# Will this change to a Trainium2 kernel pass its check?

The kernel runs 3 model parts in a row (gte, moonl, ernie) on the 8 cores of one Trainium2 chip. It is written with Tile and Bass and kept as a source tree under src/, which a build step joins into one file. The check builds it, runs it in the instruction-level simulator with the race detector on, and compares the outputs with a reference. The source before the change passes.

## The change

~~~diff
--- a/src/common/consts.py
+++ b/src/common/consts.py
@@ -20,7 +20,7 @@
     table = np.stack(mats, axis=1).astype(ml_dtypes.bfloat16)
     src = nc.inline_tensor(np.ascontiguousarray(table), name="const_matrices")
     mat = kit.sb("mats")
-    nc.sync.dma_start(out=mat[:], in_=src[:, :, :])
+    nc.scalar.dma_start(out=mat[:], in_=src[:, :, :])
     kit.mats = {n: mat[:, i, :] for i, n in enumerate(NAMES)}
     ones = kit.sb("ones")
     nc.vector.memset(ones[:], 1.0)
--- a/src/common/stream.py
+++ b/src/common/stream.py
@@ -5,19 +5,20 @@
     def __init__(self, kit):
         self.kit, self.next = kit, 0
         self.sems = [kit.tc.alloc_semaphore(f"stream{i}") for i in range(RING)]
-    def window(self, name, loads, gate=None):
-        nc, done, counts = self.kit.nc, {}, [0] * RING
+    def window(self, name, loads, gate=None, queue=None):
+        queue, done, counts = queue or self.kit.nc.sync, {}, [0] * RING
         with self.kit.tc.tile_critical(name=name, done=done) as section:
             for tile, view, src in loads:
                 i = self.next % RING
                 if counts[i]:
-                    nc.sync.wait_ge(self.sems[i], counts[i])
-                nc.sync.dma_start(out=view, in_=src).then_inc(self.sems[i], 16)
+                    queue.wait_ge(self.sems[i], counts[i])
+                queue.dma_start(out=view, in_=src).then_inc(self.sems[i], 16)
                 counts[i] += 16
                 done[(self.sems[i], counts[i])] = [tile]
                 self.next += 1
         if gate is not None:
             wait_for(self.kit, section, gate)
+        return section
 def weight(kit, name, parts=1):
     w, src = kit.sb(name), kit.ins[name]
     full, rest = divmod(src.shape[0], P)
--- a/src/ernie/plan.py
+++ b/src/ernie/plan.py
@@ -1,17 +1,17 @@
 from src.common.kit import BF16, F32, P
-from src.common.stages import E_ATT, E_END, E_FFN, E_OUT, E_QKV, G_QKV, M_ATT, M_END, M_FFN
+from src.common.stages import E_ATT, E_END, E_FFN, E_OUT, E_QKV, G_END, G_QKV, M_ATT, M_END, M_FFN
 from src.ernie.config import ALL, COLS, HEADS, KEYS, KV, PAIRS, PAST, SEQS, TILES, WIDTH
 def bufs(buf):
     return [
         buf("ernie_keys", (P, PAIRS, PAST, P), BF16, M_ATT, M_END),
-        buf("ernie_vals", (P, PAIRS, PAST, P), BF16, M_END, E_ATT),
+        buf("ernie_vals", (P, PAIRS, PAST, P), BF16, M_ATT, E_ATT),
         buf("ernie_keys_t", (P, PAIRS, PAST, P), BF16, M_FFN, E_ATT),
         buf("ernie_w_q", (P, TILES, 2048), BF16, M_FFN, E_QKV),
-        buf("ernie_w_k", (P, TILES, 256), BF16, M_FFN, E_QKV),
-        buf("ernie_w_v", (P, TILES, 256), BF16, M_FFN, E_QKV),
+        buf("ernie_w_k", (P, TILES, 256), BF16, G_END, E_QKV),
+        buf("ernie_w_v", (P, TILES, 256), BF16, G_END, E_QKV),
         buf("ernie_w_o", (P, HEADS, WIDTH), BF16, M_END, E_OUT),
-        buf("ernie_w_gate", (P, TILES, 384), BF16, M_END, E_FFN),
-        buf("ernie_w_up", (P, TILES, 384), BF16, M_END, E_FFN),
+        buf("ernie_w_gate", (P, TILES, 384), BF16, M_FFN, E_FFN),
+        buf("ernie_w_up", (P, TILES, 384), BF16, M_FFN, E_FFN),
         buf("ernie_w_down", (P, 3, WIDTH), BF16, M_END, E_FFN),
         buf("ernie_cs_row", (1, 2, 64), BF16, G_QKV, G_QKV),
         buf("ernie_cs_rep", (1, 2, P), BF16, G_QKV, G_QKV),
--- a/src/gte/load.py
+++ b/src/gte/load.py
@@ -2,12 +2,12 @@
 from src.common.transpose import rows_to_columns
 from src.gte.config import TOKENS
 def load_tokens(kit):
-    nc, me = kit.nc, kit.me
+    nc, me = kit.nc, kit.me_sync
     x = kit.ins["gte_x"][:, :].rearrange("(i r) d -> r i d", r=8)
-    nc.scalar.dma_start(out=kit.sb("gte_x_tok")[:], in_=x[me])
+    nc.sync.dma_start(out=kit.sb("gte_x_tok")[:], in_=x[me])
     tok = kit.sb("gte_cs_tok")
     for c, name in enumerate(("gte_cos", "gte_sin")):
-        nc.scalar.dma_start(out=tok[:, c, :], in_=kit.ins[name][:, :].rearrange("(i r) w -> r i w", r=8)[me])
+        nc.sync.dma_start(out=tok[:, c, :], in_=kit.ins[name][:, :].rearrange("(i r) w -> r i w", r=8)[me])
     bias = kit.sb("gte_bias")
     for i, name in enumerate(("gte_b_k", "gte_b_v", "gte_b_q")):
         nc.scalar.dma_start(out=bias[:, i, :], in_=kit.ins[name][:].rearrange("(o d) -> o d", o=1))
--- a/src/gte/plan.py
+++ b/src/gte/plan.py
@@ -1,5 +1,5 @@
 from src.common.kit import BF16, F32, P
-from src.common.stages import E_ATT, E_FFN, G_ATT, G_END, G_FFN, G_OUT, G_QKV, LOAD
+from src.common.stages import G_ATT, G_END, G_FFN, G_OUT, G_QKV, LOAD, M_FFN, M_OUT
 from src.gte.config import HEADS, KEY_TILES, TILES, TOKENS, WIDTH
 FLAT = TILES * TOKENS
 def bufs(buf):
@@ -37,8 +37,8 @@
         buf("gte_part", (P, 8, FLAT), BF16, G_FFN, G_END),
         buf("gte_recv", (P, 8, FLAT), BF16, G_FFN, G_END),
         buf("gte_sum2", (P, TILES, TOKENS), F32, G_END, G_END),
-        buf("gte_y", (P, TILES, TOKENS), BF16, G_END, E_ATT),
-        buf("gte_y_tok", (TOKENS, WIDTH), BF16, E_ATT, E_FFN),
-        buf("gte_y_all", (TOKENS, 8, WIDTH), BF16, E_ATT, E_FFN),
+        buf("gte_y", (P, TILES, TOKENS), BF16, G_END, M_OUT),
+        buf("gte_y_tok", (TOKENS, WIDTH), BF16, M_OUT, M_FFN),
+        buf("gte_y_all", (TOKENS, 8, WIDTH), BF16, M_OUT, M_FFN),
     ]
 
--- a/src/moonl/plan.py
+++ b/src/moonl/plan.py
@@ -6,11 +6,11 @@
     return [
         buf("moonl_w_kv", (P, TILES, 320), BF16, G_ATT, M_QKV),
         buf("moonl_w_q", (P, TILES, 1536), BF16, G_FFN, M_QKV),
-        buf("moonl_w_lift", (P, 2, 2048), BF16, G_FFN, M_QKV),
-        buf("moonl_w_o", (P, TILES, WIDTH), BF16, G_END, M_OUT),
+        buf("moonl_w_lift", (P, 2, 2048), BF16, G_ATT, M_QKV),
+        buf("moonl_w_o", (P, TILES, WIDTH), BF16, G_FFN, M_OUT),
         buf("moonl_w_gate", (P, TILES, 352), BF16, G_END, M_FFN),
         buf("moonl_w_up", (P, TILES, 352), BF16, G_END, M_FFN),
-        buf("moonl_w_down", (P, 3, WIDTH), BF16, M_ATT, M_FFN),
+        buf("moonl_w_down", (P, 3, WIDTH), BF16, G_END, M_FFN),
         buf("moonl_cs_tok", (TOKENS, 2, 16), BF16, G_QKV, G_QKV),
         buf("moonl_cs_rep", (TOKENS, 2, P), BF16, G_QKV, G_QKV),
         buf("moonl_cs", (P, 2, TOKENS), BF16, G_QKV, M_QKV),
--- a/src/schedule.py
+++ b/src/schedule.py
@@ -39,8 +39,8 @@
     kit.me, kit.me_sync = tc.nc.scalar.partition_id(), tc.nc.sync.partition_id()
     stage = Stages(kit)
     stage("gte load", load_consts, gte_load.load_tokens)
+    stage.stream(None, weight(kit, "gte_w_k", 2), weight(kit, "gte_w_v"), weight(kit, "gte_w_q"), queue=tc.nc.scalar)
     kit.tables.switch(EXP_LN)
-    stage.stream(None, weight(kit, "gte_w_k", 2), weight(kit, "gte_w_v"), weight(kit, "gte_w_q"))
     stage("gte prepare", gte_load.prepare)
     stage("gte keys", gte_qkv.keys)
     stage("gte values", gte_qkv.values)
@@ -49,32 +49,34 @@
     stage("vectors", load_vectors)
     stage("prepare", moonl_load.prepare, ernie_load.prepare, moonl_load.clear, moonl_load.load_mask)
     stage("gte attention", gte_attention.attention)
-    stage.stream("gte_attention", weight(kit, "gte_w_o"), *(weight(kit, f"gte_w_{n}") for n in ("gate", "up", "down")), moonl_load.latent_weight(kit))
+    stage.stream("gte_attention", *weights("gte", "o", "gate", "up", "down"), *weights("moonl", "kv", "lift"))
     stage("gte output", gte_output.output)
     stage("gte ffn", gte_ffn.ffn)
-    stage.stream("gte_ffn", *(weight(kit, f"moonl_w_{n}") for n in ("lift", "q")))
+    stage.stream("gte_ffn", *weights("moonl", "q", "o"))
     stage("gte finish", gte_finish.finish)
-    stage.stream("gte_finish", *(weight(kit, f"moonl_w_{n}") for n in ("o", "gate", "up")))
+    stage.stream("gte_finish", *weights("moonl", "gate", "up", "down"), *weights("ernie", "k", "v"))
     stage("moonl latents", moonl_load.repeat_rotary, moonl_qkv.normed, moonl_qkv.latents)
     stage("moonl keys", moonl_qkv.keys)
     stage("moonl values", moonl_qkv.values)
     stage("moonl share", moonl_qkv.share)
     stage("moonl queries", moonl_qkv.queries)
     stage("moonl attention", moonl_attention.attention)
-    stage.stream("moonl_attention", weight(kit, "moonl_w_down"), ernie_load.cache(kit, "ernie_keys", "ernie_k_past"))
+    stage.stream("moonl_attention", "ernie_keys", "ernie_vals")
     stage("moonl output", moonl_output.output)
+    stage("gte send", gte_finish.send)
     stage("moonl ffn", moonl_ffn.ffn)
-    stage.stream("moonl_ffn", *(weight(kit, f"ernie_w_{n}") for n in ("q", "k", "v")))
+    stage.stream("moonl_ffn", *weights("ernie", "q", "gate", "up"))
     stage("ernie keys", ernie_cache.transposes)
     stage("moonl finish", moonl_finish.finish)
-    stage.stream("moonl_finish", ernie_load.cache(kit, "ernie_vals", "ernie_v_past"), *(weight(kit, f"ernie_w_{n}") for n in ("o", "gate", "up", "down")))
+    stage.stream("moonl_finish", *weights("ernie", "o", "down"))
     stage("ernie qkv", ernie_qkv.normed, ernie_qkv.queries_and_keys, ernie_qkv.values)
     stage("ernie attention", ernie_attention.attention)
-    stage("gte send", gte_finish.send)
     stage("moonl send", moonl_finish.send)
     stage("ernie output", ernie_output.output)
     stage("ernie ffn", ernie_ffn.ffn)
     stage("ernie finish", ernie_finish.finish)
+def weights(layer, *names):
+    return [f"{layer}_w_{n}" for n in names]
 def load_vectors(kit):
     kit.vec.load(kit, 3)
 class Stages:
@@ -84,8 +86,14 @@
         with self.kit.nc.named_scope(name.replace(" ", "_")):
             for part in parts:
                 part(self.kit)
-    def stream(self, gate, *loads):
-        flat = [one for group in loads for one in group]
+    def stream(self, gate, *loads, queue=None):
+        flat = []
+        for load in loads:
+            flat += load_of(self.kit, load) if isinstance(load, str) else load
         with self.kit.nc.named_scope(f"stream_{gate}"):
-            self.kit.stream.window(f"stream_{gate}", flat, self.kit.marks.get(gate))
+            return self.kit.stream.window(f"stream_{gate}", flat, self.kit.marks.get(gate), queue)
+def load_of(kit, name):
+    if name in ("ernie_keys", "ernie_vals"):
+        return ernie_load.cache(kit, name, name.replace("keys", "k_past").replace("vals", "v_past"))
+    return weight(kit, name)
 
~~~

## Review

No result has been printed yet; the change moves stream loads, tile lifetimes and queues. This call asks which files exist in src/, so that the placement, semaphore and queue code can be found.

~~~text
$ wc -l src/*
    1 src/NAME
  206 src/build.py
   48 src/common/arena.py
   33 src/common/consts.py
   15 src/common/exchange.py
   37 src/common/ffn.py
   20 src/common/kit.py
   27 src/common/norm.py
   11 src/common/order.py
   15 src/common/project.py
   25 src/common/rope.py
   14 src/common/scratch.py
   20 src/common/softmax.py
    1 src/common/stages.py
   30 src/common/stream.py
   18 src/common/tables.py
   13 src/common/transpose.py
   21 src/common/vectors.py
   46 src/ernie/attention.py
   13 src/ernie/cache.py
   23 src/ernie/config.py
   20 src/ernie/ffn.py
   11 src/ernie/finish.py
   29 src/ernie/load.py
   12 src/ernie/output.py
   40 src/ernie/plan.py
   29 src/ernie/qkv.py
   52 src/gte/attention.py
   16 src/gte/config.py
   11 src/gte/ffn.py
   17 src/gte/finish.py
   17 src/gte/load.py
   17 src/gte/output.py
   43 src/gte/plan.py
   28 src/gte/qkv.py
   11 src/main.py
   48 src/moonl/attention.py
   22 src/moonl/config.py
   11 src/moonl/ffn.py
   13 src/moonl/finish.py
   30 src/moonl/load.py
   19 src/moonl/output.py
   43 src/moonl/plan.py
   64 src/moonl/qkv.py
   90 src/schedule.py
 1330 total
~~~

The list showed 45 files, among them src/common/arena.py and src/common/stream.py, the candidates for placement and stream semaphores. This call asks how arena.py places tiles and what happens when two lifetimes overlap or memory runs short.

~~~text
$ cat -n src/common/arena.py | sed -n '1,48p'
1	import math
2	from typing import NamedTuple
3	from concourse import mybir
4	SBUF_BYTES = 206 * 1024
5	BANK_BYTES = 2048
6	ALIGN = 32
7	class Buf(NamedTuple):
8	    name: str
9	    shape: tuple
10	    dtype: object
11	    born: int
12	    last: int
13	    @property
14	    def bytes(self):
15	        size = math.prod(self.shape[1:]) * mybir.dt.size(self.dtype)
16	        return -(-size // ALIGN) * ALIGN
17	def place(bufs, limit=SBUF_BYTES):
18	    out, done = {}, []
19	    for b in sorted(bufs, key=lambda b: -b.bytes * (b.last - b.born + 1)):
20	        taken = sorted((out[o.name], out[o.name] + o.bytes) for o in done if o.born <= b.last and b.born <= o.last)
21	        at = 0
22	        for low, high in taken:
23	            if at + b.bytes <= low:
24	                break
25	            at = max(at, high)
26	        assert at + b.bytes <= limit, f"no room for {b.name}: {at} + {b.bytes} bytes"
27	        assert b.name not in out, b.name
28	        out[b.name] = at
29	        done.append(b)
30	    return out
31	class Arena:
32	    def __init__(self, tc, stack, bufs):
33	        self.bufs = {b.name: b for b in bufs}
34	        self.offsets = place(bufs)
35	        self.pool = stack.enter_context(tc.sbuf_pool(name="arena", bufs=1))
36	        self.banks = stack.enter_context(tc.psum_pool(name="banks", bufs=1))
37	        self.tiles = {}
38	        self.count = 0
39	    def sb(self, name):
40	        if name not in self.tiles:
41	            b = self.bufs[name]
42	            self.tiles[name] = self.pool.tile(list(b.shape), b.dtype, name=name, offset=self.offsets[name])
43	        return self.tiles[name]
44	    def ps(self, bank, shape, dtype, banks=1):
45	        self.count += 1
46	        size = math.prod(shape[1:]) * mybir.dt.size(dtype)
47	        assert size <= banks * BANK_BYTES and bank + banks <= 8, (bank, shape)
48	        return self.banks.tile(list(shape), dtype, name=f"ps{self.count}", offset=bank * BANK_BYTES)
~~~

The list gave src/common/stream.py 30 lines. This call asks how a window waits, counts its semaphores and takes its gate, and what order of loads weight produces.

~~~text
$ cat -n src/common/stream.py | sed -n '1,30p'
1	from src.common.kit import P
2	from src.common.order import wait_for
3	RING = 8
4	class Stream:
5	    def __init__(self, kit):
6	        self.kit, self.next = kit, 0
7	        self.sems = [kit.tc.alloc_semaphore(f"stream{i}") for i in range(RING)]
8	    def window(self, name, loads, gate=None):
9	        nc, done, counts = self.kit.nc, {}, [0] * RING
10	        with self.kit.tc.tile_critical(name=name, done=done) as section:
11	            for tile, view, src in loads:
12	                i = self.next % RING
13	                if counts[i]:
14	                    nc.sync.wait_ge(self.sems[i], counts[i])
15	                nc.sync.dma_start(out=view, in_=src).then_inc(self.sems[i], 16)
16	                counts[i] += 16
17	                done[(self.sems[i], counts[i])] = [tile]
18	                self.next += 1
19	        if gate is not None:
20	            wait_for(self.kit, section, gate)
21	def weight(kit, name, parts=1):
22	    w, src = kit.sb(name), kit.ins[name]
23	    full, rest = divmod(src.shape[0], P)
24	    loads, width = [], src.shape[1]
25	    for i in range(parts):
26	        low, high = full * i // parts, full * (i + 1) // parts
27	        loads.append((w, w[:, low:high, :width], src[low * P : high * P, :].rearrange("(k p) n -> p k n", p=P)))
28	    if rest:
29	        loads.append((w, w[:rest, full, :width], src[full * P :, :]))
30	    return loads
~~~

The lines showed first-fit placement by lifetime, and windows whose counts restart at 0 on 8 shared semaphores. Among the hazards to decide are placement, semaphore reuse across two queues, and queue order. The arena uses born and last stage numbers for each tile. This call asks what numbers src/common/stages.py gives to the stage names that the change moves between.

~~~text
$ cat -n src/common/stages.py | sed -n '1,1p'
1	(LOAD, G_QKV, G_ATT, G_OUT, G_FFN, G_END, M_QKV, M_ATT, M_OUT, M_FFN, M_END, E_QKV, E_ATT, E_OUT, E_FFN, E_END) = range(16)
~~~

The changed gte/plan.py ends gte_y at M_OUT. This call asks for all lifetimes and sizes in the unchanged gte plan.

~~~text
$ cat -n src/gte/plan.py | sed -n '1,43p'
1	from src.common.kit import BF16, F32, P
2	from src.common.stages import E_ATT, E_FFN, G_ATT, G_END, G_FFN, G_OUT, G_QKV, LOAD
3	from src.gte.config import HEADS, KEY_TILES, TILES, TOKENS, WIDTH
4	FLAT = TILES * TOKENS
5	def bufs(buf):
6	    weights = [buf(f"gte_w_{w}", (P, TILES, WIDTH), BF16, *((G_ATT, G_OUT) if w == "o" else (LOAD, G_QKV))) for w in ("k", "v", "q", "o")]
7	    weights += [buf(f"gte_w_{w}", (P, TILES, 384), BF16, G_ATT, G_FFN) for w in ("gate", "up")]
8	    weights += [buf("gte_w_down", (P, 3, WIDTH), BF16, G_ATT, G_FFN)]
9	    return weights + [
10	        buf("gte_x_tok", (TOKENS, WIDTH), BF16, LOAD, G_QKV),
11	        buf("gte_cs_tok", (TOKENS, 2, 32), BF16, LOAD, G_QKV),
12	        buf("gte_cs_rep", (TOKENS, 2, P), BF16, LOAD, G_QKV),
13	        buf("gte_cs", (P, 2, TOKENS), BF16, LOAD, G_QKV),
14	        buf("gte_bias", (1, 3, WIDTH), BF16, LOAD, G_QKV),
15	        buf("gte_x", (P, TILES, TOKENS), BF16, LOAD, G_OUT),
16	        buf("gte_raw_k", (P, TILES, TOKENS), BF16, G_QKV, G_QKV),
17	        buf("gte_raw_q", (P, TILES, TOKENS), BF16, G_QKV, G_QKV),
18	        buf("gte_one", (P, FLAT), F32, G_QKV, G_QKV),
19	        buf("gte_two", (P, FLAT), F32, G_QKV, G_QKV),
20	        buf("gte_k", (P, FLAT), BF16, G_QKV, G_ATT),
21	        buf("gte_v", (TOKENS, WIDTH), BF16, G_QKV, G_ATT),
22	        buf("gte_q", (P, TILES, 2, TOKENS), BF16, LOAD, G_ATT),
23	        buf("gte_k_all", (P, 8, FLAT), BF16, LOAD, G_ATT),
24	        buf("gte_k_tiles", (P, TILES, KEY_TILES, P), BF16, G_ATT, G_ATT),
25	        buf("gte_v_all", (P, KEY_TILES, WIDTH), BF16, LOAD, G_ATT),
26	        buf("gte_max", (TOKENS, HEADS), F32, G_ATT, G_ATT),
27	        buf("gte_diag", (TOKENS, HEADS, TOKENS), BF16, G_ATT, G_ATT),
28	        buf("gte_p", (P, 2 * KEY_TILES, FLAT), BF16, G_ATT, G_ATT),
29	        buf("gte_inv0", (P, 3, TOKENS), F32, G_ATT, G_ATT),
30	        buf("gte_inv1", (P, 3, TOKENS), F32, G_ATT, G_ATT),
31	        buf("gte_mix", (P, TILES, TOKENS), BF16, G_ATT, G_OUT),
32	        buf("gte_sum1", (P, TILES, TOKENS), F32, G_OUT, G_OUT),
33	        buf("gte_x1", (P, TILES, TOKENS), F32, G_OUT, G_END),
34	        buf("gte_x1_half", (P, FLAT), BF16, G_OUT, G_FFN),
35	        buf("gte_x1_all", (P, 8, FLAT), BF16, G_ATT, G_FFN),
36	        buf("gte_hid", (P, 3, 640), BF16, G_FFN, G_FFN),
37	        buf("gte_part", (P, 8, FLAT), BF16, G_FFN, G_END),
38	        buf("gte_recv", (P, 8, FLAT), BF16, G_FFN, G_END),
39	        buf("gte_sum2", (P, TILES, TOKENS), F32, G_END, G_END),
40	        buf("gte_y", (P, TILES, TOKENS), BF16, G_END, E_ATT),
41	        buf("gte_y_tok", (TOKENS, WIDTH), BF16, E_ATT, E_FFN),
42	        buf("gte_y_all", (TOKENS, 8, WIDTH), BF16, E_ATT, E_FFN),
43	    ]
~~~

The change brings moonl_w_lift, moonl_w_o and moonl_w_down forward. This call asks for all lifetimes and sizes in the unchanged moonl plan.

~~~text
$ cat -n src/moonl/plan.py | sed -n '1,43p'
1	from src.common.kit import BF16, F32, P
2	from src.common.stages import E_ATT, E_END, E_FFN, G_ATT, G_END, G_FFN, G_QKV, M_ATT, M_END, M_FFN, M_OUT, M_QKV
3	from src.moonl.config import KEY_TILES, TILES, TOKENS, WIDTH
4	FLAT = TILES * TOKENS
5	def bufs(buf):
6	    return [
7	        buf("moonl_w_kv", (P, TILES, 320), BF16, G_ATT, M_QKV),
8	        buf("moonl_w_q", (P, TILES, 1536), BF16, G_FFN, M_QKV),
9	        buf("moonl_w_lift", (P, 2, 2048), BF16, G_FFN, M_QKV),
10	        buf("moonl_w_o", (P, TILES, WIDTH), BF16, G_END, M_OUT),
11	        buf("moonl_w_gate", (P, TILES, 352), BF16, G_END, M_FFN),
12	        buf("moonl_w_up", (P, TILES, 352), BF16, G_END, M_FFN),
13	        buf("moonl_w_down", (P, 3, WIDTH), BF16, M_ATT, M_FFN),
14	        buf("moonl_cs_tok", (TOKENS, 2, 16), BF16, G_QKV, G_QKV),
15	        buf("moonl_cs_rep", (TOKENS, 2, P), BF16, G_QKV, G_QKV),
16	        buf("moonl_cs", (P, 2, TOKENS), BF16, G_QKV, M_QKV),
17	        buf("moonl_h", (P, TILES, TOKENS), BF16, M_QKV, M_QKV),
18	        buf("moonl_lat", (P, 2, TOKENS), BF16, M_QKV, M_QKV),
19	        buf("moonl_raw_k", (P, 1, TOKENS), BF16, M_QKV, M_QKV),
20	        buf("moonl_raw_q", (64, TILES, TOKENS), BF16, M_QKV, M_QKV),
21	        buf("moonl_k", (P, TILES + 1, TOKENS), BF16, G_QKV, M_ATT),
22	        buf("moonl_v", (TOKENS, WIDTH), BF16, M_QKV, M_ATT),
23	        buf("moonl_q", (P, TILES, 2, TOKENS), BF16, G_QKV, M_ATT),
24	        buf("moonl_q_rot", (P, TILES, 2, TOKENS), BF16, G_QKV, M_ATT),
25	        buf("moonl_k_all", (P, 8, FLAT + TOKENS), BF16, M_QKV, M_ATT),
26	        buf("moonl_v_all", (P, KEY_TILES, WIDTH), BF16, M_QKV, M_ATT),
27	        buf("moonl_k_tiles", (P, TILES + 1, KEY_TILES, P), BF16, G_QKV, M_ATT),
28	        buf("moonl_max", (P, TILES), F32, M_ATT, M_ATT),
29	        buf("moonl_diag", (P, TILES, P), BF16, M_ATT, M_ATT),
30	        buf("moonl_p", (P, TILES, 320), BF16, M_ATT, M_ATT),
31	        buf("moonl_inv0", (P, 4, TOKENS), F32, M_ATT, M_ATT),
32	        buf("moonl_inv1", (P, 4, TOKENS), F32, M_ATT, M_ATT),
33	        buf("moonl_mix", (P, TILES, TOKENS), BF16, M_ATT, M_OUT),
34	        buf("moonl_x1", (P, TILES, TOKENS), F32, M_OUT, M_END),
35	        buf("moonl_h2", (P, FLAT), BF16, M_OUT, M_FFN),
36	        buf("moonl_h2_all", (P, 8, FLAT), BF16, M_ATT, M_FFN),
37	        buf("moonl_hid", (P, 3, 512), BF16, M_FFN, M_FFN),
38	        buf("moonl_part", (P, 8, FLAT), BF16, M_FFN, M_END),
39	        buf("moonl_recv", (P, 8, FLAT), BF16, M_FFN, M_END),
40	        buf("moonl_y", (P, TILES, TOKENS), BF16, M_END, E_END),
41	        buf("moonl_y_tok", (TOKENS, WIDTH), BF16, E_ATT, E_FFN),
42	        buf("moonl_y_all", (TOKENS, 8, WIDTH), BF16, E_ATT, E_FFN),
43	    ]
~~~

The windows are built with tile_critical and a done map. This call asks where docs/ states the done and clearing rules.

~~~text
$ grep -rnE 'done=|done`|critical.*(clear|semaphore|reset|engine)|(clear|reset).*critical' docs
(library or docs, not printed)
~~~

With parts=1 the weight function gives one load per weight and a second for a remainder; gte_w_k is loaded in 2 parts. The tile sizes rest on constants such as TOKENS, KEY_TILES and TILES. This call asks for their values in the configs.

~~~text
$ grep -rnE '^(TOKENS|KEY_TILES|TILES|WIDTH|HEADS|KEYS|PAIRS|PAST|SEQS|COLS|ALL|[A-Z_, ]+) = ' src
src/main.py:3:EIGHT = ("core_a", "core_b", "hbm")
src/gte/config.py:3:TOKENS = 80
src/gte/config.py:4:WIDTH = 768
src/gte/config.py:5:TILES = 6
src/gte/config.py:6:HEADS = 12
src/gte/config.py:7:KEY_TILES = 5
src/gte/config.py:8:SCALE = 0.125
src/gte/config.py:9:EPS = 1e-5
src/gte/plan.py:4:FLAT = TILES * TOKENS
src/gte/attention.py:4:GROUP = 3
src/gte/attention.py:5:SHARE = 3
src/ernie/config.py:3:SEQS = 3
src/ernie/config.py:4:ALL = 24
src/ernie/config.py:5:TILES = 8
src/ernie/config.py:6:HEADS = 16
src/ernie/config.py:7:KV = 2
src/ernie/config.py:8:GROUP = 8
src/ernie/config.py:9:PAST = 11
src/ernie/config.py:10:KEYS = PAST + 1
src/ernie/config.py:11:PAIRS = SEQS * KV
src/ernie/config.py:12:COLS = PAIRS * GROUP
src/ernie/config.py:13:HALF = KEYS // 2
src/ernie/config.py:14:SCALE = 0.088388348
src/ernie/config.py:15:EPS = 1e-6
src/ernie/config.py:16:WIDTH = 1024
src/ernie/load.py:5:HIDDEN = -(2.0**100)
src/moonl/config.py:3:TOKENS = 64
src/moonl/config.py:4:FIRST = 16
src/moonl/config.py:5:TILES = 8
src/moonl/config.py:6:OF_GTE = 6
src/moonl/config.py:7:HEADS = 16
src/moonl/config.py:8:NOPE, ROPE = 64, 32
src/moonl/config.py:9:LATENT = 256
src/moonl/config.py:10:KEY_TILES = 4
src/moonl/config.py:11:SCALE = 0.132680694
src/moonl/config.py:12:EPS = 1e-6
src/moonl/config.py:13:WIDTH = 1024
src/moonl/plan.py:4:FLAT = TILES * TOKENS
src/moonl/attention.py:4:SHARE = 4
src/moonl/attention.py:5:UNITS = []
(60 lines in all)
~~~

Among what the grep pointed to for sections and done values are 02-tile.md lines 118 to 160; the configs gave sizes. In the changed kernel the largest stage is M_FFN, below 180000 of 210944 bytes. This call asks how shared semaphores in several sections are ordered.

~~~text
$ cat -n docs/trainium-docs/programming-models/02-tile.md | sed -n '116,166p'
(library or docs, not printed)
~~~

Lines 147 to 157 of 02-tile.md, in other words, for sections with done=: values count from the entry, so a semaphore listed there may be shared by several sections. Tile raises the body's own wait_ge by what that semaphore has already reached, and holds an increment back as long as an earlier section still owes it some of its count. The change places a gather to gte_y_all between moonl output and moonl ffn. This call asks how exchange.py sends, on which engine, and what protects the receiving tile.

~~~text
$ grep -rnE . src/common/exchange.py
1:from src.common.kit import CORES
2:GROUPS = [list(range(CORES))]
3:def exchange(kit, moves):
4:    with kit.tc.collective(replica_groups=GROUPS, shared_outs=[m[1] for m in moves], sems=len(moves)) as cc:
5:        incs = []
6:        for (kind, out, src, pattern, sizes), sem in zip(moves, cc.sems):
7:            incs.append(cc.remote_dma_broadcast_einops(out, src, remote_sem=sem, sizes=sizes, **{kind: pattern}))
8:        for (_, out, _, _, _), sem, inc in zip(moves, cc.sems, incs):
9:            cc.wait_inc(sem, inc, acquire=[out])
10:def gather(out, src):
11:    return ("repeat", out, src, "R p f -> S p R f", None)
12:def gather_rows(out, src, groups):
13:    return ("repeat", out, src, "R (j i) f -> S (R i) j f", {"j": groups})
14:def scatter(out, src):
15:    return ("rearrange", out, src, "R p S f -> S p R f", None)
~~~

Exchange uses a collective with remote DMAs. The gte send stage will run straight after moonl output, and gte_y now ends at M_OUT. This call asks what moonl/output.py does with banks, tiles and the exchange.

~~~text
$ grep -rnE . src/moonl/output.py
1:from src.common.exchange import exchange, gather
2:from src.common.kit import Act, Alu, P
3:from src.common.norm import inverse_rms, scale_tile
4:from src.common.project import project
5:from src.moonl.config import EPS, FIRST, OF_GTE, TILES, TOKENS, WIDTH
6:def output(kit):
7:    nc, w, mix, x = kit.nc, kit.sb("moonl_w_o"), kit.sb("moonl_mix"), kit.sb("gte_y")
8:    ps = kit.ps(0, [P, TILES, TOKENS])
9:    project(kit, ps, TILES, lambda k, m: w[:, k, m * P : (m + 1) * P], lambda k: mix[:, k, :])
10:    x1, h2 = kit.sb("moonl_x1"), kit.sb("moonl_h2")
11:    for low, high in ((0, OF_GTE), (OF_GTE, TILES)):
12:        nc.vector.tensor_tensor(out=x1[:, low:high, :], in0=ps[:, low:high, :], in1=x[:, : high - low, FIRST:], op=Alu.add)
13:    squares, rstd = kit.sb("square")[:].rearrange("p (t n) -> p t n", n=TOKENS), kit.sb("rstd")[:, :TOKENS]
14:    nc.scalar.activation(squares, x1[:], Act.Square)
15:    inverse_rms(kit, rstd, squares, range(TILES), WIDTH, EPS, 1)
16:    gain = kit.vec.col("moonl_g_m")
17:    for t in range(TILES):
18:        scale_tile(kit, h2[:, t * TOKENS : (t + 1) * TOKENS], x1[:, t, :], gain[:, t : t + 1], rstd)
19:    exchange(kit, [gather(kit.sb("moonl_h2_all")[:], h2[:])])
~~~

This call follows the receiving side of the moved gather: whether a sender to gte_y_all waits until the receiver has freed the bytes. It asks where docs describe the ready signals and shared_outs of a collective.

~~~text
$ grep -rnE 'shared_outs|ready signal' docs/trainium-docs/programming-models/02-tile.md
(library or docs, not printed)
~~~

Line 87 of 02-tile.md names the shared_outs of tc.collective as one of the places where a tile that other cores write can be listed; exchange.py line 4 uses it. Open: the library's handshake code and the scheduled order on sync were not read. Does the changed kernel pass the check with these points open?

## Verdict

1. The change moves weights and the ernie_vals cache to earlier windows, puts the first window on scalar, and sends gte output before moonl ffn.
2. Memory: place in arena.py compares the born and last stages. Worked by hand, ernie_vals lies at 32768 to 49664 from M_ATT; moonl_w_q at 16384 to 40960 ends at M_QKV. moonl_w_lift lies at 40960 to 49152 and also ends at M_QKV. gte_y_all takes 16384 to 28672 for M_OUT and M_FFN; ernie_w_o comes there at M_END. M_FFN has a sum near 179000 of 210944 bytes, so memory likely suffices.
3. Lifetimes: moonl/output.py takes gte_y in line 7 and reads it in line 12, at M_OUT, and send reads it directly after, within the new last stage.
4. Semaphores: the windows hold 4, 6, 2, 6, 6, 3 and 2 loads, so no window uses one of the 8 semaphores twice. Sections with done= may share the semaphores listed there: Tile holds an increment back as long as an earlier section still owes the semaphore some of its count, likely also for scalar followed by sync.
5. Queues: load_tokens takes its index from me_sync for sync DMAs.
6. The risk that weighs most is the moved gather: peers write gte_y_all. exchange.py line 4 lists it in shared_outs, and line 9 waits with acquire. The library's handshake and the scheduled sync order stay open, but a pass is likely.

Forecast: passes.

## The check

~~~text
tile_stack_gte_moonl_ernie.py: 43 modules, 1177 lines
Relative error of output 0 in the simulator: 3.479e-03
Relative error of output 1 in the simulator: 6.226e-03
Relative error of output 2 in the simulator: 7.831e-03
1 passed
~~~

## What the pass rests on

The changed kernel passed, with relative errors up to 7.831e-03, so the open handshake and sync order did no harm in this run. The birth stage of ernie_vals is tested because its load moved ahead of moonl ffn. Does a birth at M_END, with the load left in the moonl_attention window, put it on a live moonl weight and stop the build?

The birth of ernie_vals at M_ATT keeps its bytes off tiles alive when the moonl_attention window fills it. With M_END, first fit over the printed sizes puts ernie_vals at 99328 to 116224, above keys_t, and moonl_w_down (G_END to M_FFN) at 99328 to 105472. That weight is loaded in the earlier gte_finish window and likely read in moonl ffn, traced after ernie_vals is created. The load of ernie_vals would wait for its release, while later sync loads and readers wait in turn, so Tile's scheduler should likely find a cycle.

~~~diff
--- a/src/ernie/plan.py
+++ b/src/ernie/plan.py
@@ -4,7 +4,7 @@
 def bufs(buf):
     return [
         buf("ernie_keys", (P, PAIRS, PAST, P), BF16, M_ATT, M_END),
-        buf("ernie_vals", (P, PAIRS, PAST, P), BF16, M_ATT, E_ATT),
+        buf("ernie_vals", (P, PAIRS, PAST, P), BF16, M_END, E_ATT),
         buf("ernie_keys_t", (P, PAIRS, PAST, P), BF16, M_FFN, E_ATT),
         buf("ernie_w_q", (P, TILES, 2048), BF16, M_FFN, E_QKV),
         buf("ernie_w_k", (P, TILES, 256), BF16, G_END, E_QKV),
~~~

Deadlock at the build: Tile's scheduler reports a deadlock waiting for tile slots, with ernie_vals or the stream_moonl_attention section waiting for the release of moonl_w_down or another live moonl weight; the simulator does not run.

~~~text
tile_stack_gte_moonl_ernie.py: 43 modules, 1177 lines
Relative error of output 0 in the simulator: 3.479e-03
Relative error of output 1 in the simulator: 6.226e-03
Relative error of output 2 in the simulator: 7.831e-03
1 passed
~~~

The birth of ernie_vals at M_END did not stop the build: the run passed. By hand its bytes lay on moonl_w_down, but likely the window could simply run after moonl ffn, which needs none of its tiles. Does a late birth for ernie_w_k, whose window also loads moonl ffn's own weights, close a cycle?

The birth of ernie_w_k at G_END keeps it off the moonl ffn weights loaded in its own gte_finish window. With M_END it lives only in M_END and E_QKV; first fit by hand gives 146944 to 151040, under moonl_w_gate at 146944 to 152576 (5632 bytes, G_END to M_FFN). Within one section the load of ernie_w_k must then wait until moonl ffn has read moonl_w_gate, while moonl ffn waits for the same section to load that weight. Delaying the section cannot help, so the scheduler should stop.

~~~diff
--- a/src/ernie/plan.py
+++ b/src/ernie/plan.py
@@ -7,7 +7,7 @@
         buf("ernie_vals", (P, PAIRS, PAST, P), BF16, M_ATT, E_ATT),
         buf("ernie_keys_t", (P, PAIRS, PAST, P), BF16, M_FFN, E_ATT),
         buf("ernie_w_q", (P, TILES, 2048), BF16, M_FFN, E_QKV),
-        buf("ernie_w_k", (P, TILES, 256), BF16, G_END, E_QKV),
+        buf("ernie_w_k", (P, TILES, 256), BF16, M_END, E_QKV),
         buf("ernie_w_v", (P, TILES, 256), BF16, G_END, E_QKV),
         buf("ernie_w_o", (P, HEADS, WIDTH), BF16, M_END, E_OUT),
         buf("ernie_w_gate", (P, TILES, 384), BF16, M_FFN, E_FFN),
~~~

Deadlock at the build: Tile's scheduler reports a wait for tile slots around ernie_w_k and moonl_w_gate, or the section stream_gte_finish. The simulator does not run.

~~~text
tile_stack_gte_moonl_ernie.py: 43 modules, 1177 lines
E   concourse.bass_interp.DeadlockException: Deadlock detected!
E   Tile ernie_w_k_940 (needed by I-2716, InstRemoteWaitInc from src/common/stream.py:10) is waiting for a slot of tag 'offset=146944 bytes=4096 bufs=1 align_bytes=32' of pool 'arena' (bufs=1); live tiles on the bytes of that tag's free slots: moonl_w_gate_937.
E   Tile ernie_w_down_2006 (needed by I-2736, InstRemoteWaitInc from src/common/stream.py:10) is waiting for a slot of tag 'offset=136704 bytes=6144 bufs=1 align_bytes=32' of pool 'arena' (bufs=1); all of that tag's slots are held by moonl_w_down_939.
E   If the tiles on a line above must be live at the same time, raise bufs= for their tag or give some of them another tag.
E   If tiles on the same bytes must be live at the same time, give one of them other bytes, for example with offset= or a larger ring window.
Core 0 deadlocked waiting for tile slot ernie_w_k_940 (space=SB, bytes=524288, tag=Some("offset=146944 bytes=4096 bufs=1 align_bytes=32_arena_95")) in I-2716
Core 0 deadlocked waiting for tile slot ernie_w_down_2006 (space=SB, bytes=786432, tag=Some("offset=136704 bytes=6144 bufs=1 align_bytes=32_arena_95")) in I-2736
(cores stuck: [0]; every core's waits and its program are in check.log)
1 failed
~~~

## Why

The second try bears out one part of the pass: in src/ernie/plan.py, ernie_w_k is born at G_END, so place in src/common/arena.py keeps it off moonl_w_gate, which the same gte_finish window loads for moonl ffn. With birth at M_END, Tile's scheduler stopped the build: ernie_w_k waited for offset 146944, where moonl_w_gate was live. The runs do not isolate the semaphores, the queues or the moved gather. The first try slipped in taking an overlap worked by hand as enough for a cycle: ernie_vals is loaded in the moonl_attention window, moonl_w_down in the earlier gte_finish window, and that run passed. In these runs, birth at M_END failed for ernie_w_k, loaded in one window with the weight on its bytes, and held for ernie_vals, loaded in a later window than moonl_w_down.

Read before the verdict: src/common/arena.py:1-48, src/common/stream.py:1-30, src/common/stages.py:1-1, src/gte/plan.py:1-43, src/moonl/plan.py:1-43, docs/trainium-docs/programming-models/02-tile.md:116-166.
